# Will this change to a Trainium2 kernel pass its check?

The kernel runs 4 model parts in a row (falcon, t5enc, olmo, t5dec) on the 8 cores of one Trainium2 chip. It is written with Tile and Bass and kept as a source tree under src/, which a build step joins into one file. The check builds it, runs it in the instruction-level simulator with the race detector on, and compares the outputs with a reference. The source before the change passes.

## The change

~~~diff
--- a/src/olmo/plan.py
+++ b/src/olmo/plan.py
@@ -8,7 +8,7 @@
     prob0=32, prob1=33, qh0=35, kh0=35.5, qh1=36, kh1=36.5, wo=168,
     x2T=32, hT=40, part=44,
     wg0=92, wu0=96, wg1=100, wu1=104, wg2=108, wu2=112, wg3=116, wu3=120, wg4=124,
-    wu4=148, wg5=152, wu5=156, wg6=160, wu6=164, wg7=168, wu7=172,
+    wu4=148, wg5=152, wu5=164, wg6=168, wu6=172, wg7=156, wu7=160,
     **{f"wd{k}": 92 + 4 * k for k in range(8)},
     mix_all1=132, part_all0=136,
     late=140,
~~~

## Review

The diff moves wu5, wg6, wu6, wg7 and wu7 in the table of src/olmo/plan.py; nothing else is printed yet. This look asks what the whole table holds, in which unit its numbers are, and which other names lie at the slots 152 to 175.

~~~text
$ cat -n src/olmo/plan.py | sed -n '1,60p'
1	from src.common.arena import X_AT, Plan
2	from src.common.config import CW, D, KB, KD, P, block
3	from src.common.stream import Load, one_row
4	from src.olmo.config import E, F, FT
5	SBUF = dict(
6	    xT=0,
7	    w_q0=32, w_q1=36, w_k0=40, w_k1=44, w_v0=48, w_v1=52, comb=112, ang4=113,
8	    prob0=32, prob1=33, qh0=35, kh0=35.5, qh1=36, kh1=36.5, wo=168,
9	    x2T=32, hT=40, part=44,
10	    wg0=92, wu0=96, wg1=100, wu1=104, wg2=108, wu2=112, wg3=116, wu3=120, wg4=124,
11	    wu4=148, wg5=152, wu5=156, wg6=160, wu6=164, wg7=168, wu7=172,
12	    **{f"wd{k}": 92 + 4 * k for k in range(8)},
13	    mix_all1=132, part_all0=136,
14	    late=140,
15	    gm=29.5,
16	)
17	LANDING = dict(y_all0=4160, y_all1=4160, part_all1=4 * KB, y_own0=544, y_own1=544, ssq_all=512)
18	BANKS = dict(
19	    xt=(4, 5, 6, 7), q=(0, 2), k=(1, 3), v=(4, 5), ang=3, gb=(1, 2), gm=7, st=6,
20	    tot=6, keys=(0, 4), queries=(1, 7), sc=((2, 3), (6, 0)), pt=((4, 1), (4, 5)), mx=((2, 3), (6, 7)),
21	    x2=((0, 1, 2, 3), (6, 7, 4, 5)), y=((4, 5), (6, 7)), gu=range(8),
22	    dn=(((0,), (1,), (2,), (3,)), ((5,), (6,), (7, 2), (5, 3))),
23	    oss=(6, 0), ft=(0, 6), fo=(4, 7),
24	)
25	def plan():
26	    fixed, at = {name: int(at * KB) for name, at in SBUF.items()}, 180 * KB
27	    fixed["mix_all0"] = X_AT["t5dec"]
28	    for name, size in LANDING.items():
29	        fixed[name], at = at, at + size
30	    return Plan(fixed, [(8 * KB, 20 * KB), (at, 204 * KB + 896), (20 * KB, 31 * KB)], BANKS)
31	def half_load(s, n):
32	    m, h = ("w_q", "w_k", "w_v")[n // 2], n % 2
33	    one = s.filled(f"{m}{h}", [P, 8, CW], s.ins[m].rearrange("(h p k) n -> h p k n", p=P, k=8)[h])
34	    s.w |= {(m, 8 * h + k): one.tile[:, k, :] for k in range(8)}
35	    return one
36	def first_loads(s):
37	    ins = s.ins
38	    s.grow, s.gm8, s.ang4 = s.tile("grow", [1, 3, CW]), s.tile("gm8", [8, CW]), s.tile("ang4", [64, 2, 4, 64])
39	    loads = [Load(s.grow, one_row(ins[m]), s.grow[:, j, :]) for j, m in enumerate(("g_qn", "g_kn", "g_a2"))]
40	    loads.append(Load(s.gm8, ins["g_m2"].rearrange("(b c) -> b c", b=8)))
41	    angles = lambda m: ins[m].rearrange("(a b) e -> a b e", b=4)
42	    loads += [Load(s.ang4, angles(m), s.ang4[:, j, :, :]) for j, m in enumerate(("cos", "sin"))]
43	    s.stream.load(loads)
44	def wo_load(s):
45	    one = s.filled("wo", [P, KD, CW], s.ins["w_o"].rearrange("(h e) n -> e h n", e=E))
46	    s.wo = one.tile
47	    return one
48	def ffn_tiles(s):
49	    s.wgu, s.gu_loads = {}, []
50	    views = [s.ins[m].rearrange("(r p i) n -> p r i n", p=P, i=2) for m in ("w_gate", "w_up")]
51	    for r in range(KD // 2):
52	        for j in range(2):
53	            s.gu_loads.append(s.filled(f"w{'gu'[j]}{r}", [P, 2, F], views[j][:, r, :, :]))
54	            s.wgu[j, r] = s.gu_loads[-1].tile
55	    s.down_loads = s.filled_parts("wd", FT, [P, D], lambda k: s.ins["w_down"][block(k), :])
56	    s.wd = [one.tile for one in s.down_loads]
~~~

The table is in KB: wo is at 168, wg6 and wu6 now take 168 and 172, wu5 goes to 164, wg7 and wu7 to 156 and 160. X_AT and "t5dec" point to other stages sharing the arena. This look asks where ffn_tiles, gu_loads, wgu, wo_load and s.wo are used.

~~~text
$ grep -rnE 'ffn_tiles|gu_loads|wgu|wo_load|s\.wo\b|down_loads|X_AT|late\b' src
src/common/arena.py:6:X_AT = {"t5enc": 32 * KB, "olmo": 140 * KB, "olmo own": 31 * KB, "t5dec": 128 * KB}
src/common/attention.py:2:from src.common.pe import accumulate, transposes
src/common/attention.py:4:    return accumulate(nc, ps, [(ident, mask)], stop=False, **how)
src/common/attention.py:17:    return accumulate(nc, out, ((left(b), right(b)) for b in blocks))
src/common/pe.py:2:def accumulate(nc, out, pairs, start=True, stop=True, then=None, **how):
src/common/pe.py:13:        last = accumulate(nc, out(m), ((weight(k, m), x(k)) for k in ks), **how)
src/common/pe.py:38:    return accumulate(nc, ps, ((term.broadcast_to([term.shape[0], P]), ident) for term in terms), **how)
src/common/pe.py:40:    return accumulate(nc, ps, [(ones[0:1, :], row)])
src/common/pe.py:44:        accumulate(nc, ps[:, k : k + 1], [(rows[:, k, :], ones[0:1, 0:1])], start=k == 0, stop=k == n - 1)
src/common/norms.py:2:from src.common.pe import accumulate
src/common/norms.py:32:    return accumulate(nc, ps, ((ones, part) if row else (part, ones) for part in squares))
src/t5dec/stages.py:5:from src.common.pe import accumulate, project_T
src/t5dec/stages.py:25:        accumulate(self.nc, out, pairs, then=self.ex.forget_all, **how)
src/olmo/stages.py:14:from src.olmo.plan import ffn_tiles, first_loads, half_load, plan, wo_load
src/olmo/stages.py:31:    s.stream.load([wo_load(s)])
src/olmo/stages.py:32:    ffn_tiles(s)
src/olmo/stages.py:94:    s.stream.load(s.gu_loads[:2], gate=[s.ssq_all[:]])
src/olmo/stages.py:134:    s.stream.load(s.gu_loads[2:4], after=fill("mixed")[0])
src/olmo/stages.py:143:    s.stream.load(s.gu_loads[4:8], after=fill("rows")[-1])
src/olmo/stages.py:146:    s.stream.load(s.gu_loads[8:])
src/olmo/stages.py:147:    for one in s.down_loads:
src/olmo/stages.py:159:    early, late = range(0, 4), range(4, 8)
src/olmo/stages.py:166:    gate_up_open(s, late)
src/olmo/stages.py:167:    gate_up(s, late, range(0, 4))
src/olmo/stages.py:174:    s.late = s.tile("late", [P, 4, CW], F32)
src/olmo/final.py:4:from src.common.pe import accumulate
src/olmo/final.py:12:    accumulate(s.nc, s.folded[:], pairs, start=half != 1, stop=half != 0)
src/olmo/final.py:17:    gained = lambda: s.nc.vector.tensor_tensor(out=s.late[:, 2 + i, :], in0=y, in1=s.gm[:], op=ALU.mult)
src/olmo/final.py:22:    accumulate(s.nc, total[:], [(s.blk[:], st[:, 0:1])])
src/olmo/final.py:25:    st, t = s.fs[i], s.late[:, 2 + i, :]
src/olmo/final.py:27:        out=out, in0=t, scalar=st[:, 1:2], in1=s.late[:, i, :], op0=ALU.mult, op1=ALU.add
src/olmo/plan.py:1:from src.common.arena import X_AT, Plan
src/olmo/plan.py:14:    late=140,
src/olmo/plan.py:27:    fixed["mix_all0"] = X_AT["t5dec"]
src/olmo/plan.py:44:def wo_load(s):
src/olmo/plan.py:46:    s.wo = one.tile
src/olmo/plan.py:48:def ffn_tiles(s):
src/olmo/plan.py:49:    s.wgu, s.gu_loads = {}, []
src/olmo/plan.py:53:            s.gu_loads.append(s.filled(f"w{'gu'[j]}{r}", [P, 2, F], views[j][:, r, :, :]))
src/olmo/plan.py:54:            s.wgu[j, r] = s.gu_loads[-1].tile
(89 lines in all)
~~~

The plan of src/olmo/plan.py fixes tiles by name with Plan, imported from src/common/arena.py. This look, following the same diff, asks where fixed addresses of this kind are set in the other plans and where SBUF tables are defined in src.

~~~text
$ grep -rnE 'SBUF = |Plan\(|1[4-7][0-9]\b' src
src/common/arena.py:6:X_AT = {"t5enc": 32 * KB, "olmo": 140 * KB, "olmo own": 31 * KB, "t5dec": 128 * KB}
src/common/constants.py:15:        self.nc, self.arena, self.plan = nc, arena, Plan({}, [(CONST_AT, SBUF_BYTES)])
src/t5dec/plan.py:5:SBUF = {
src/t5dec/plan.py:8:    "wck": 56, "wcv": 64, "kT": 72, "v": 176,
src/t5dec/plan.py:9:    "wq": 152, "wv": 160, "wk": 168, "wo": 195, "wcq": 180, "g_a_row": 16, "g_c_row": 203, "g_m_row": 203.5,
src/t5dec/plan.py:10:    "x_squares": 52, "mix1_all": 136, "u1_all": 144, "u2_all": 140, "mix2_all": 188, "outg": 176, "hid_all": 56,
src/t5dec/plan.py:12:    "wg2": 160, "wu2": 165, "wg3": 170, "wu3": 152,
src/t5dec/plan.py:13:    **{f"wd{n}": at for n, at in enumerate((20, 22.5, 25, 27.5, 120, 157, 0, 2.5))},
src/t5dec/plan.py:26:    small = [(124, 128), (148, 152), (192.125, 195), (204, 204.875), (30, 52)]
src/t5dec/plan.py:27:    return Plan(fixed, [(int(lo * KB), int(hi * KB)) for lo, hi in small], BANKS)
src/olmo/plan.py:5:SBUF = dict(
src/olmo/plan.py:8:    prob0=32, prob1=33, qh0=35, kh0=35.5, qh1=36, kh1=36.5, wo=168,
src/olmo/plan.py:11:    wu4=148, wg5=152, wu5=156, wg6=160, wu6=164, wg7=168, wu7=172,
src/olmo/plan.py:14:    late=140,
src/olmo/plan.py:17:LANDING = dict(y_all0=4160, y_all1=4160, part_all1=4 * KB, y_own0=544, y_own1=544, ssq_all=512)
src/olmo/plan.py:30:    return Plan(fixed, [(8 * KB, 20 * KB), (at, 204 * KB + 896), (20 * KB, 31 * KB)], BANKS)
src/falcon/plan.py:3:SBUF = dict(
src/falcon/plan.py:11:    x=92, xn=100, h=108, w_qkv=124, v=148, ka=153, qa=161, pt=169, mix=181, junk=182,
src/falcon/plan.py:13:    w_down1=124, w_down2=140, recv=156, part=168, rest=181,
src/falcon/plan.py:23:    return Plan(fixed, [(189 * KB, 204 * KB)])
src/t5enc/plan.py:9:SBUF = dict(
src/t5enc/plan.py:15:    w_d=164,
src/t5enc/plan.py:47:    return Plan(fixed, [(189 * KB, SSQ), (SSQ + 2 * KB, 204 * KB), *rest], BANKS)
~~~

The greps showed the gate and up loads go in list order: src/olmo/stages.py:94, 134, 143 and 146 load slices 0:2, 2:4, 4:8 and 8 onward, so the moved tiles are in the last. wo_load runs at line 31. This look asks what surrounds the three later loads.

~~~text
$ cat -n src/olmo/stages.py | sed -n '88,166p'
88	    flat = lambda t, dims: t[:].rearrange(f"p {dims}h t -> p {dims}(h t)")
89	    s.ex.exchange(f"heads{i}", flat(s.mix_all[i], "r "), flat(mt, ""), BY_SENDER, group="sends")
90	def attention(s, fill):
91	    act, dve = s.nc.scalar.copy, s.nc.vector.tensor_copy
92	    fill("squares")
93	    qk_scales(s)
94	    s.stream.load(s.gu_loads[:2], gate=[s.ssq_all[:]])
95	    kh = [scale_keys(s, i, s.kr[i]) for i in range(NT)]
96	    qh = [scale_queries(s, i, s.qr[i]) for i in range(NT)]
97	    open_scores(s, 0)
98	    project(s, s.vps[1], "w_v", 1, range(0, 5))
99	    for i in range(NT):
100	        heads_T(s, "keys", kh[i], s.kT, i, dve)
101	        heads_T(s, "queries", qh[i], s.qT, i, act)
102	    scores(s, 0)
103	    open_scores(s, 1)
104	    scores(s, 1)
105	    row_max(s, 0, 0)
106	    row_max(s, 0, 1)
107	    exponentials(s, 0, 0)
108	    exponentials(s, 0, 1)
109	    row_max(s, 1, 0)
110	    project(s, s.vps[1], "w_v", 1, range(5, 11))
111	    s.keep_warm(1, 1)
112	    normalize(s, 0, 0)
113	    normalize(s, 0, 1)
114	    exponentials(s, 1, 0)
115	    row_max(s, 1, 1)
116	    exponentials(s, 1, 1)
117	    probs_T(s, 0)
118	    mt = mix_heads(s, 0)
119	    send_mix(s, 0, mt)
120	    project(s, s.vps[1], "w_v", 1, range(11, KD))
121	    act(s.v[1][:], s.vps[1][:])
122	    s.x2T = s.tile("x2T", [P, KD, T])
123	    s.keep_warm(1, 0)
124	    normalize(s, 1, 0)
125	    normalize(s, 1, 1)
126	    probs_T(s, 1)
127	    mt = mix_heads(s, 1)
128	    send_mix(s, 1, mt)
129	    make_late_constants(s)
130	def output_projection(s, fill, store, share):
131	    s.ys = []
132	    s.ex.reuse("ssq")
133	    x_part(s, 0)
134	    s.stream.load(s.gu_loads[2:4], after=fill("mixed")[0])
135	    store(3)
136	    for i in range(NT):
137	        s.ys.append(o_project(s, i))
138	        s.ex.exchange(f"y{i}", s.y_all[i][:], s.ys[i][:], BY_SENDER, group="sends")
139	    for i in range(NT):
140	        s.ex.broadcast("own_y", s.y_own[i][:], s.ys[i][:], TOKENS, group="sends")
141	    s.ex.arrive("own_y")
142	    s.plan.leave(0)
143	    s.stream.load(s.gu_loads[4:8], after=fill("rows")[-1])
144	    store(4)
145	    store(5)
146	    s.stream.load(s.gu_loads[8:])
147	    for one in s.down_loads:
148	        s.stream.load([one])
149	    x_part(s, 1, (0, 1))
150	    s.ex.hold("y1")
151	    share()
152	def hidden(s):
153	    act, dve = s.nc.scalar.copy, s.nc.vector.tensor_copy
154	    y_norm(s, 0)
155	    see(s.nc.tensor, [s.y_all[0][:]])
156	    x_part(s, 1, (2, 3))
157	    for q, evac in enumerate((act, act, dve, dve)):
158	        y_part(s, 0, q, evac)
159	    early, late = range(0, 4), range(4, 8)
160	    gate_up_open(s, early)
161	    gate_up(s, early, range(0, 4), slice(0, P))
162	    y_norm(s, 1)
163	    for q, evac in enumerate((act, act, dve, dve)):
164	        y_part(s, 1, q, evac)
165	    gate_up(s, early, range(0, 4), slice(P, T))
166	    gate_up_open(s, late)
~~~

The second grep showed src/t5dec/plan.py:8-12 with wq at 152, wv at 160, wk at 168, wg2 at 160, wu3 at 152 and others near the moved slots; whether that stage is before or after olmo is not shown. This look asks how src orders the stages and where gu_loads-like loads of the next stage begin.

~~~text
$ grep -rnE 't5dec|olmo|prefetch|upcoming|first_loads' src
src/main.py:2:from src.olmo.config import input_shard_spec as spec_olmo
src/main.py:4:from src.t5dec.config import input_shard_spec as spec_t5dec
src/main.py:6:SPECS = {"falcon": spec_falcon, "t5enc": spec_t5enc, "olmo": spec_olmo, "t5dec": spec_t5dec}
src/main.py:9:def tile_stack_falcon_t5_olmo_t5dec_kernel(tc, ins, outs):
src/NAME:1:stack_falcon_t5_olmo_t5dec
src/schedule.py:5:from src.olmo import stages as olmo
src/schedule.py:6:from src.t5dec import stages as t5dec
src/schedule.py:8:LAYERS = {"falcon": falcon.Falcon, "t5enc": t5enc.Encoder, "olmo": olmo.Decoder, "t5dec": t5dec.CrossDecoder}
src/schedule.py:14:    ("t5enc", t5enc.hidden, ("olmo", olmo.load_half), ("t5dec", t5dec.load_source)),
src/schedule.py:15:    ("olmo", olmo.early),
src/schedule.py:16:    ("t5enc", t5enc.rows, ("olmo", olmo.transposes)),
src/schedule.py:17:    ("olmo", olmo.load_ahead, ("t5dec", t5dec.load_keys), ("t5enc", t5enc.store)),
src/schedule.py:18:    ("olmo", olmo.queries_keys_values),
src/schedule.py:19:    ("olmo", olmo.attention, ("t5dec", t5dec.fill)),
src/schedule.py:20:    ("olmo", olmo.output_projection, ("t5dec", t5dec.fill), ("t5enc", t5enc.store), ("t5dec", t5dec.share)),
src/schedule.py:21:    ("t5dec", t5dec.early),
src/schedule.py:22:    ("olmo", olmo.hidden),
src/schedule.py:23:    ("olmo", olmo.down_and_rows, ("t5dec", t5dec.fill), ("t5dec", t5dec.early_rest)),
src/schedule.py:24:    ("t5dec", t5dec.load_behind_x),
src/schedule.py:25:    ("t5dec", t5dec.self_attention, *(("olmo", work) for work in (olmo.last_fold, olmo.last_sums, olmo.last_scales, olmo.last_rows))),
src/schedule.py:26:    ("t5dec", t5dec.cross),
src/schedule.py:27:    ("t5dec", t5dec.feed_forward, ("olmo", olmo.last_stores)),
src/common/arena.py:6:X_AT = {"t5enc": 32 * KB, "olmo": 140 * KB, "olmo own": 31 * KB, "t5dec": 128 * KB}
src/t5dec/stages.py:8:from src.t5dec.config import (
src/t5dec/stages.py:11:from src.t5dec.cross import cross_attention
src/t5dec/stages.py:12:from src.t5dec.ffn import down_matmuls, ffn_banks, ffn_hidden, ffn_matmuls
src/t5dec/stages.py:13:from src.t5dec.memory import OWN_TILES, share_tiles, units
src/t5dec/stages.py:14:from src.t5dec.plan import UNIT_BANKS, ffn, first_loads, mem, plan, square, w_down
src/t5dec/stages.py:15:from src.t5dec.project import gained_residual, project_residual, residual_by_token, square_row
src/t5dec/stages.py:16:from src.t5dec.selfatt import (
src/t5dec/stages.py:22:        super().__init__(prog, "t5dec", plan())
src/t5dec/stages.py:39:    st.stream.load(square(st, "wcv") + first_loads(st) + square(st, "wq"))
src/t5dec/cross.py:5:from src.t5dec.config import EPS, HALF, HD, S, UNITS_X, half
src/t5dec/cross.py:6:from src.t5dec.memory import units
src/t5dec/project.py:3:from src.t5dec.config import T
src/t5dec/plan.py:4:from src.t5dec.config import FL, RT
src/t5dec/plan.py:34:def first_loads(st):
src/t5dec/memory.py:5:from src.t5dec.config import RT
src/t5dec/memory.py:6:from src.t5dec.selfatt import gains, own_x_columns
src/t5dec/ffn.py:2:from src.t5dec.config import T
(64 lines in all)
~~~

src/schedule.py:20-24 puts t5dec.early between olmo.output_projection and olmo.hidden, so t5dec work is emitted before hidden reads the gate tiles. src/t5dec/stages.py:39 loads square wq, placed at 152 by src/t5dec/plan.py:9. This look asks in which schedule function that load stands.

~~~text
$ cat -n src/t5dec/stages.py | sed -n '18,80p'
18	    token_inv_rms, x_scales, x_squares, x_transposed,
19	)
20	class CrossDecoder(Layer):
21	    def __init__(self, prog):
22	        super().__init__(prog, "t5dec", plan())
23	        self.unit_banks = self.banks(UNIT_BANKS)
24	    def sum(self, out, pairs, **how):
25	        accumulate(self.nc, out, pairs, then=self.ex.forget_all, **how)
26	    def project(self, out, weight, x, **how):
27	        project_T(self.nc, out, weight, x, then=self.ex.forget_all, **how)
28	def load_source(st, n):
29	    st.stream.load(mem(st, n), desc=SMALL)
30	def load_keys(st):
31	    st.tile("kT", [P, 2, S])
32	    st.tile("v", [P, RT, CW])
33	    st.stream.load(mem(st, OWN_TILES - 1) + square(st, "wck"))
34	def fill(st, place):
35	    return units(st, UNITS_OLMO[place])
36	def share(st):
37	    share_tiles(st)
38	def early(st):
39	    st.stream.load(square(st, "wcv") + first_loads(st) + square(st, "wq"))
40	def early_rest(st, after):
41	    st.stream.load(square(st, "wk"), after=after)
42	def load_behind_x(st):
43	    st.stream.load(square(st, "wv") + square(st, "wo") + square(st, "wcq"), gate=st.prog.next_x.rows)
44	def landing_zones(st):
45	    names = ("mix1_all", "u1_all", "u2_all")
46	    st.mix1_all, st.u1_all, st.u2_all = (st.tile(name, [P, KD, T]) for name in names)
47	    st.mix2_all = st.tile("mix2_all", [P, 2, KD, HALF])
48	    st.rows1, st.rows2 = (st.tile(name, [N_CORES, T], F32) for name in ("rows1", "rows2"))
49	    st.arriving = [st.mix1_all, st.u1_all, st.rows1, st.mix2_all, st.u2_all, st.rows2]
50	    st.ex.land(*st.arriving)
51	    st.ex.reuse("own0", "own1", "y0", "y1", "own_y", "part0", "part03")
52	def flat(t):
53	    return t[:].rearrange("p k t -> p (k t)")
54	def eight_slots(t, n):
55	    return flat(t)[:, 1024 * n : 1024 * n + 1024]
56	def self_attention(st, last_fold, last_sums, last_scales, last_rows):
57	    [st.x] = st.prog.next_x.rows
58	    own_columns(st.nc.gpsimd, st.tile("xs", [P, CW])[:], st.x, st.prog.pid(st.nc.gpsimd))
59	    ssq = x_squares(st)
60	    x_transposed(st)
61	    self_qk(st, "qsT", "wq", act_copy(st))
62	    x_scales(st, ssq)
63	    self_qk(st, "ksT", "wk", dve_scaled(st))
64	    scores = self_scores(st)
65	    prob, sums = self_softmax(st, scores)
66	    self_v(st)
67	    last_fold(0)
68	    pT, rq = self_probT(st, prob, sums)
69	    last_fold(1)
70	    mix1 = self_mix(st, pT, rq)
71	    landing_zones(st)
72	    st.ex.broadcast("self", flat(st.mix1_all), flat(mix1), SPREAD, group="sends")
73	    st.ex.arrive("self", hold=True)
74	    last_sums()
75	    st.ex.reuse("x_next")
76	    st.stream.load(square(st, "wco"), after=units(st, UNITS_B[0])[-1])
77	    last_scales()
78	    last_rows()
79	    units(st, UNITS_B[1])
80	    st.ex.settle("sends")
~~~

src/olmo/plan.py:51-54 makes the tiles wg and wu through s.filled, and the gate_up calls of olmo.hidden (schedule line 22) come later. Some reads stand in a gate_up function named at src/olmo/stages.py:160-167. This look asks in which order src/olmo/ffn.py reads and frees tiles 5 to 7, if it holds that function.

~~~text
$ cat -n src/olmo/ffn.py | sed -n '1,60p'
1	from src.common.config import ACTF, ALU, F32, KD, P, block
2	from src.common.gated import gated_section
3	from src.common.pe import accumulate
4	from src.olmo.config import FT, T
5	def gate_up_open(s, ms):
6	    for m in ms:
7	        s.gu[m] = s.bank("gu", [P, 2, T], n=m)
8	        s.gu_fresh.add(m)
9	def _gate_up_one(s, m, k, j, cols, start):
10	    pair = (s.wgu[j, k // 2][:, k % 2, block(m)], s.x2T[:, k, cols])
11	    return accumulate(s.nc, s.gu[m][:, j, cols], [pair], start=start, stop=k == KD - 1, skip_group_check=True)
12	def gate_up(s, ms, ks, cols=slice(0, T)):
13	    for k in ks:
14	        for m in ms:
15	            for j in range(2):
16	                _gate_up_one(s, m, k, j, cols, m in s.gu_fresh)
17	                s.gu_fresh.discard(m)
18	def finish_hidden(s, ks):
19	    nc = s.nc
20	    s.hT = [s.tile(f"hT{m}", [P, T], key="hT", plus=512 * m) for m in range(FT)]
21	    sg = [s.tile(f"sg{j}", [P, T], F32) for j in range(2)]
22	    weights = [s.wgu[j, r] for r in sorted({k // 2 for k in ks}) for j in range(2)]
23	    done = {("pe", FT): [*weights, s.x2T], ("act", FT): []}
24	    done |= {("mul", m + 1): [s.hT[m], s.gu[m]] for m in range(FT)}
25	    done["mul", FT] += sg
26	    silu = lambda m: nc.scalar.activation(sg[m % 2][:], s.gu[m][:, 0, :], ACTF.Silu)
27	    multiply = lambda m: nc.vector.tensor_tensor(out=s.hT[m][:], in0=s.gu[m][:, 1, :], in1=sg[m % 2][:], op=ALU.mult)
28	    products = lambda m: [_gate_up_one(s, m, k, j, slice(0, T), False) for k in ks for j in range(2)][-1]
29	    gated_section(s.relay, "hidden", done, FT, 2, products, silu, multiply)
30	def down(s, i, n, part=None):
31	    halves = len(s.plan.banks["dn"][i][n])
32	    w = 512 // halves
33	    for c in range(halves) if part is None else (part,):
34	        ps = s.bank("dn", [P, w], n=(i, n, c))
35	        down_sum(s, ps, i, n * 512 + c * w, range(FT))
36	        down_copy(s, ps, i, n, c)
37	def down_sum(s, ps, i, lo, ks):
38	    pairs = ((s.hT[k][:, block(i)], s.wd[k][:, lo : lo + ps.shape[1]]) for k in ks)
39	    accumulate(s.nc, ps[:], pairs, start=ks[0] == 0, stop=ks[-1] == FT - 1)
40	def down_copy(s, ps, i, n, c=0):
41	    w = ps.shape[1]
42	    copy = s.nc.vector.tensor_copy if (n + c) % 2 and i == 0 else s.nc.scalar.copy
43	    copy(s.part[i][n][:, c * w : (c + 1) * w], ps[:])
44	def down_late_last(s, i, ns):
45	    ps = {n: s.bank("dn", [P, 512], n=(i, n, 0)) for n in ns}
46	    for ks in (range(0, 4), range(4, 6), range(6, FT)):
47	        for n in ns:
48	            down_sum(s, ps[n], i, n * 512, ks)
49	            if ks[-1] == FT - 1:
50	                down_copy(s, ps[n], i, n)
~~~

X_AT and Plan come from src/common/arena.py. This look asks how Plan and the arena allocate a fixed tile whose bytes another tile still holds, and which wait or release follows.

~~~text
$ cat -n src/common/arena.py | sed -n '1,80p'
1	from concourse import mybir
2	from src.common.config import BF16, F32, KB, P
3	SBUF_BYTES = 212_480
4	BANK, BANKS = 2048, 8
5	CONST_AT = 209_792
6	X_AT = {"t5enc": 32 * KB, "olmo": 140 * KB, "olmo own": 31 * KB, "t5dec": 128 * KB}
7	def size_of(shape, dtype):
8	    size = mybir.dt.size(dtype)
9	    for n in shape[1:]:
10	        size *= n
11	    return -(-size // 32) * 32
12	class Plan:
13	    def __init__(self, fixed, small, banks=()):
14	        self.fixed, self.free, self.placed = fixed, [list(stretch) for stretch in small], {}
15	        self.banks = dict(banks)
16	        self.asked = set()
17	    def check(self):
18	        entries = {*self.fixed, *(("bank", name) for name in self.banks)}
19	        assert self.asked >= entries, entries - self.asked
20	    def leave(self, n):
21	        self.free[n][0] = self.free[n][1]
22	    def place(self, key, size):
23	        self.asked.add(key)
24	        if key in self.fixed:
25	            return self.fixed[key]
26	        if key not in self.placed:
27	            stretch = next((s for s in self.free if s[0] + size <= s[1]), None)
28	            assert stretch, f"no {size} bytes left for {key}: {self.free}"
29	            self.placed[key] = stretch[0]
30	            stretch[0] += size
31	        return self.placed[key]
32	class Banks:
33	    def __init__(self, arena, order):
34	        self.arena, self.order, self.turn = arena, list(order), 0
35	    def next(self, shape, dtype=F32, name="turn"):
36	        index = self.order[self.turn % len(self.order)]
37	        self.turn += 1
38	        return self.arena.bank(f"{name}_b{index}", index, shape, dtype)
39	class Arena:
40	    def __init__(self, sbuf, psum):
41	        self.sbuf, self.psum = sbuf, psum
42	    def tile(self, plan, name, shape, dtype=BF16, key=None, plus=0, bufs=1):
43	        size = size_of(shape, dtype)
44	        at = plan.place(key or name, size * bufs) + plus
45	        assert shape[0] <= P and at + size * bufs <= SBUF_BYTES, (name, at, size)
46	        return self.sbuf.tile(list(shape), dtype, name=name, offset=at, bufs=bufs)
47	    def bank(self, name, index, shape, dtype=F32):
48	        assert index * BANK + size_of(shape, dtype) <= BANKS * BANK, (name, index)
49	        return self.psum.tile(list(shape), dtype, name=name, offset=BANK * index)
~~~

Plan.place returns offsets, and sbuf.tile takes them, so overlap is left to the tile library. src/t5dec/stages.py:39 loads wq before hidden reads, while src/olmo/ffn.py:22-23 lists the weights of the section's ks under the done entry ("pe", FT). Hazards: wq waiting on wg7, bytes shared, queue blocking. This look asks which weights hidden leaves to the section.

~~~text
$ cat -n src/olmo/stages.py | sed -n '152,215p'
152	def hidden(s):
153	    act, dve = s.nc.scalar.copy, s.nc.vector.tensor_copy
154	    y_norm(s, 0)
155	    see(s.nc.tensor, [s.y_all[0][:]])
156	    x_part(s, 1, (2, 3))
157	    for q, evac in enumerate((act, act, dve, dve)):
158	        y_part(s, 0, q, evac)
159	    early, late = range(0, 4), range(4, 8)
160	    gate_up_open(s, early)
161	    gate_up(s, early, range(0, 4), slice(0, P))
162	    y_norm(s, 1)
163	    for q, evac in enumerate((act, act, dve, dve)):
164	        y_part(s, 1, q, evac)
165	    gate_up(s, early, range(0, 4), slice(P, T))
166	    gate_up_open(s, late)
167	    gate_up(s, late, range(0, 4))
168	    gate_up(s, range(0, 8), range(4, 14))
169	    s.nc.scalar.preload_act_table_set("silu_and_others")
170	    finish_hidden(s, range(14, KD))
171	def down_and_rows(s, fill, load):
172	    s.nc.scalar.preload_act_table_set("natural_log_exp_and_others")
173	    s.ex.reuse("heads0", "heads1")
174	    s.late = s.tile("late", [P, 4, CW], F32)
175	    part = lambda i, n: s.tile(f"part{i}_{n}", [P, 512], key="part", plus=(4 * i + n) * KB)
176	    s.part = [[part(i, n) for n in range(4)] for i in range(NT)]
177	    def send_part(i, n, name, cols=slice(0, 512)):
178	        s.ex.broadcast(name, s.part_all[i][n][:, cols], s.part[i][n][:, cols], TOKENS_STACKED, group="sends")
179	    s.own_ss = {}
180	    down_late_last(s, 0, (0, 1, 2))
181	    for n in range(4):
182	        if n == 3:
183	            down(s, 0, n)
184	        send_part(0, n, "part03" if n == 3 else "part0")
185	    s.ex.arrive("part0")
186	    s.ex.arrive("part03")
187	    for i in range(NT):
188	        own_sums(s, i)
189	        last = own_rows(s, i)
190	    load(last)
191	    for n in range(2):
192	        down(s, 1, n)
193	        send_part(1, n, "part1")
194	    square_rows(s, fold(s, 0), 0)
195	    rows0 = s.tile("rows0", [P, CW])
196	    ps = s.bank("dn", [P, CW], n=(1, 2, 0))
197	    down_sum(s, ps, 1, 2 * 512, range(0, 4))
198	    row_scales(s, 0)
199	    down_sum(s, ps, 1, 2 * 512, range(4, FT))
200	    down_copy(s, ps, 1, 2, 0)
201	    norm_and_add(s, 0, rows0[:])
202	    slots = s.slots = s.mix_all[1][:].rearrange("p r h t -> p r (h t)")
203	    s.nc.gpsimd.memset(slots[0:1, 0, 0:1], 0.0)
204	    rows_to_all(s, rows0[:])
205	    down(s, 1, 2, 1)
206	    send_part(1, 2, "part1")
207	    for c in range(2):
208	        down(s, 1, 3, c)
209	        send_part(1, 3, "part1", block(c, CW))
210	    s.ex.arrive("part1")
211	    fill("last")
212	def last_fold(s, n):
213	    s.last_y = fold(s, 1, n)
214	def last_sums(s):
215	    square_rows(s, s.last_y, 1)
~~~

The arena look did not show any wait: reuse of bytes rests on sbuf.tile. finish_hidden passes done with weights to gated_section, imported from src/common/gated.py at src/olmo/ffn.py:2. This look asks how that section handles those tiles.

~~~text
$ cat -n src/common/gated.py | sed -n '1,70p'
1	def gated_section(relay, name, done, count, depth, products, activate, multiply, scale=None, between=None):
2	    nc, lag = relay.nc, 1 if scale else 0
3	    first = nc.vector if scale else nc.scalar
4	    with relay.section(name, done):
5	        for n in range(count):
6	            relay.step("pe", products(n))
7	        for n in range(count + lag):
8	            if n < count:
9	                if n >= depth:
10	                    relay.wait(first, "mul", n - depth + 1)
11	                relay.wait(first, "pe", n + 1)
12	                if scale:
13	                    relay.step("dve", scale(n))
14	                    relay.wait(nc.scalar, "dve", n + 1)
15	                relay.step("act", activate(n))
16	            if between:
17	                between(n)
18	            if n >= lag:
19	                relay.wait(nc.vector, "act", n - lag + 1)
20	                relay.step("mul", multiply(n - lag))
~~~

gated.py:4 only opens relay.section with done; ffn.py:22-23 puts weights for range(14, KD), so likely wg7 and wu7, in the section after wq's load was emitted. This look asks where section, load and filled are defined and which critical or release calls stand in them.

~~~text
$ grep -rnE 'def (section|step|load|filled|square|see|first_loads|_[a-z_]*)\(|critical|release|dma_start|wait_ge|after|done|class |self_sem|pending' src/common
src/common/handover.py:5:class NextX:
src/common/handover.py:6:    def __init__(self, rows, own=None, sums=None):
src/common/handover.py:23:def _store(tc, pairs, queue=None, **how):
src/common/handover.py:25:        (queue or tc.nc.sync).dma_start(out=out, in_=rows, **how)
src/common/arena.py:12:class Plan:
src/common/arena.py:13:    def __init__(self, fixed, small, banks=()):
src/common/arena.py:32:class Banks:
src/common/arena.py:33:    def __init__(self, arena, order):
src/common/arena.py:39:class Arena:
src/common/arena.py:40:    def __init__(self, sbuf, psum):
src/common/gated.py:1:def gated_section(relay, name, done, count, depth, products, activate, multiply, scale=None, between=None):
src/common/gated.py:4:    with relay.section(name, done):
src/common/stream.py:3:class Load:
src/common/stream.py:4:    def __init__(self, tile, src, out=None):
src/common/stream.py:17:class Stream:
src/common/stream.py:19:    def __init__(self, tc):
src/common/stream.py:24:    def load(self, loads, *, depth=RING, desc=None, gate=(), after=None):
src/common/stream.py:28:        if after is not None:
src/common/stream.py:29:            behind(self.tc, section, after, "leave the DMA engines to what comes first")
src/common/stream.py:34:            last = self.nc.sync.dma_start(out=out, in_=src)
src/common/stream.py:39:        return self.nc.gpsimd.dma_start(out=out, in_=in_)
src/common/stream.py:40:    def _section(self, loads, queue, ring, depth, desc):
src/common/stream.py:45:        count, done = {}, {}
src/common/stream.py:48:            done[sem, count[sem.name]] = [one.tile]
src/common/stream.py:50:        with self.tc.tile_critical(done=done, name="stream"):
src/common/stream.py:54:                    queue.wait_ge(sem, count[sem.name])
src/common/stream.py:56:                queue.dma_start(out=out, in_=src, **how).then_inc(sem, 16)
src/common/order.py:10:def see(engine, aps):
src/common/order.py:12:class Relay:
src/common/order.py:13:    def __init__(self, tc):
src/common/order.py:17:    def section(self, name, done):
src/common/order.py:18:        by_sem = {(self.sems[count], value): tiles for (count, value), tiles in done.items()}
src/common/order.py:19:        with self.tc.tile_critical(name=name, done=by_sem):
src/common/order.py:21:    def step(self, count, inst):
src/common/order.py:24:        engine.wait_ge(self.sems[count], value)
src/common/constants.py:13:class Constants:
src/common/constants.py:14:    def __init__(self, nc, arena):
src/common/constants.py:16:    def _tile(self, name, shape, **how):
src/common/constants.py:26:    def _ident(self):
src/common/constants.py:28:    def _identf(self):
(75 lines in all)
~~~

src/common/stream.py:50 and src/common/order.py:19 showed that both the stream's loads and the hidden section are tile_critical sections with done tiles. Still open: whether a section emitted earlier can wait on a tile that a later section frees. This look asks what docs says of critical sections, their order and their done tiles.

~~~text
$ grep -rnE 'tile_critical|critical section|[Cc]ritical.*(order|wait|release|slot|engine|done)' docs
(library or docs, not printed)
~~~

The docs result pointed to docs/trainium-docs/programming-models/02-tile.md, lines 135 and 522. Whether traced order binds two sections with done was not shown, and stays open. The question is whether the changed kernel blocks there.

## Verdict

1. The change moves five gate and up tiles within the bytes 152 to 176 KB and leaves wg5 at 152. src/olmo/stages.py:146 loads all six in one load call, so the set of bytes it needs, including wo at 168, is unchanged.
2. What changes is the successor. src/t5dec/plan.py:9 puts wq at 152; its likely size is 8 KB (wv follows at 160). Before, wq followed wg5 and wu5; now it follows wg5 and wg7.
3. src/schedule.py:20-22 emits t5dec.early, which loads wq (src/t5dec/stages.py:39), before olmo.hidden.
4. wg5 and wu5 are read by ordinary matmuls in gate_up (src/olmo/stages.py:168, blocks 4 to 13). wg7 is read for blocks 14 on in finish_hidden (line 170), and src/olmo/ffn.py:22-23 frees it by the done entry ("pe", FT) of the section "hidden".
5. src/common/stream.py:50 and src/common/order.py:19 make both sides tile_critical sections. The earlier stream section now needs a slot that the later section frees.
6. wk, after the section (src/schedule.py:23), and wv (line 24) come later and do not have this order problem.
7. Bytes: sbuf.tile receives overlapping offsets, so a lost wait is unlikely but was not read. A stale relay count is open too.
8. The risk that weighs most is step 5: likely each section waits for the other, so a deadlock. The ordering rule for sections with done was not read in full.

Forecast: deadlock.

## The check

~~~text
tile_stack_falcon_t5_olmo_t5dec.py: 50 modules, 3327 lines
E   concourse.bass_interp.DeadlockException: Deadlock detected!
E   Tile wq_22410 (needed by I-26052, InstRemoteWaitInc from src/common/stream.py:50) is waiting for a slot of tag 'offset=155648 bytes=8192 bufs=1 align_bytes=32' of pool 'arena' (bufs=1); live tiles on the bytes of that tag's free slots: wg7_17175.
E   If tiles on the same bytes must be live at the same time, give one of them other bytes, for example with offset= or a larger ring window.
Core 0 deadlocked waiting for tile slot wq_22410 (space=SB, bytes=1048576, tag=Some("offset=155648 bytes=8192 bufs=1 align_bytes=32_arena_95")) in I-26052
(cores stuck: [0]; every core's waits and its program are in check.log)
1 failed
~~~

## Finding the cause

The check answered that the kernel deadlocks in the build: wq, 8192 bytes at offset 155648, waits for live tile wg7. How the section "hidden" gets stuck behind it is not shown. This look, from the path in the message, asks what check.log says of wg7, wq and the waiting engines.

~~~text
$ grep -rnE 'wg7|wq_22410|waiting|I-26052|[Dd]eadlock|live tiles|hidden' check.log
6:Core 0, ins I-26053, InstNoOp from src/common/stream.py:50 deadlocked waiting for instruction I-26052, InstRemoteWaitInc from src/common/stream.py:50 to start in instruction I-26053
7:Core 0, ins I-22412, BassTileCriticalSection from src/common/stream.py:50 deadlocked waiting for instruction I-26053, InstNoOp from src/common/stream.py:50 to start in instruction I-22412
8:Core 0, ins I-22412, BassTileCriticalSection from src/common/stream.py:50 deadlocked waiting for instruction I-26052, InstRemoteWaitInc from src/common/stream.py:50 to start in instruction I-22412
9:Core 0, ins I-22418, InstRemoteWaitInc from src/common/stream.py:50 deadlocked waiting for instruction I-22412, BassTileCriticalSection from src/common/stream.py:50 to start in instruction I-22418
10:Core 0, ins I-22419, InstRemoteWaitInc from src/common/stream.py:50 deadlocked waiting for instruction I-22412, BassTileCriticalSection from src/common/stream.py:50 to start in instruction I-22419
11:Core 0, ins I-22419, InstRemoteWaitInc from src/common/stream.py:50 deadlocked waiting for instruction I-22418, InstRemoteWaitInc from src/common/stream.py:50 to start in instruction I-22419
12:Core 0, ins I-22420, InstRemoteWaitInc from src/common/stream.py:50 deadlocked waiting for instruction I-22412, BassTileCriticalSection from src/common/stream.py:50 to start in instruction I-22420
13:Core 0, ins I-22420, InstRemoteWaitInc from src/common/stream.py:50 deadlocked waiting for instruction I-22419, InstRemoteWaitInc from src/common/stream.py:50 to start in instruction I-22420
14:Core 0, ins I-22421, InstRemoteWaitInc from src/common/stream.py:50 deadlocked waiting for instruction I-22412, BassTileCriticalSection from src/common/stream.py:50 to start in instruction I-22421
15:Core 0, ins I-22421, InstRemoteWaitInc from src/common/stream.py:50 deadlocked waiting for instruction I-22420, InstRemoteWaitInc from src/common/stream.py:50 to start in instruction I-22421
16:Core 0, ins I-22422, InstRemoteWaitInc from src/common/stream.py:50 deadlocked waiting for instruction I-26052, InstRemoteWaitInc from src/common/stream.py:50 to complete in instruction I-22422
17:Core 0, ins I-22422, InstRemoteWaitInc from src/common/stream.py:50 deadlocked waiting for instruction I-22412, BassTileCriticalSection from src/common/stream.py:50 to start in instruction I-22422
18:Core 0, ins I-22422, InstRemoteWaitInc from src/common/stream.py:50 deadlocked waiting for instruction I-22421, InstRemoteWaitInc from src/common/stream.py:50 to start in instruction I-22422
19:Core 0, ins I-26054, InstNoOp from src/common/stream.py:50 deadlocked waiting for instruction I-22412, BassTileCriticalSection from src/common/stream.py:50 to start in instruction I-26054
20:Core 0, ins I-26054, InstNoOp from src/common/stream.py:50 deadlocked waiting for instruction I-22422, InstRemoteWaitInc from src/common/stream.py:50 to start in instruction I-26054
[cut]
~~~

The message names I-26052, an InstRemoteWaitInc from src/common/stream.py:50, the line of the stream's section, as the instruction that needs wq. Which engine the section holds, and what follows it there, was not shown. This look asks how Stream chooses the queue, which loads share one section and where the section is entered.

~~~text
$ cat -n src/common/stream.py | sed -n '1,60p'
1	from src.common.config import P
2	from src.common.order import behind, see
3	class Load:
4	    def __init__(self, tile, src, out=None):
5	        self.tile, self.src, self.out = tile, src, tile[:] if out is None else out
6	    def ends(self):
7	        return self.out, self.src() if callable(self.src) else self.src
8	def by_rows(matrix):
9	    return matrix.rearrange("(p k) c -> p k c", p=P)
10	def by_blocks(matrix):
11	    return matrix.rearrange("(k p) c -> p k c", p=P)
12	def one_row(vector):
13	    return vector.rearrange("(o c) -> o c", o=1)
14	def on_all(vector):
15	    return vector.unsqueeze(0).broadcast_to((P, *vector.shape))
16	SMALL = 1024
17	class Stream:
18	    RING, SIDE = 16, 4
19	    def __init__(self, tc):
20	        self.tc, self.nc = tc, tc.nc
21	        sems = lambda name, count: [tc.alloc_semaphore(f"{name}{n}") for n in range(count)]
22	        self.ring, self.side = sems("ring", self.RING), sems("side", self.SIDE)
23	        self.turn = {id(self.ring): 0, id(self.side): 0}
24	    def load(self, loads, *, depth=RING, desc=None, gate=(), after=None):
25	        if gate:
26	            see(self.nc.sync, gate)
27	        section = self._section(loads, self.nc.sync, self.ring, depth, desc)
28	        if after is not None:
29	            behind(self.tc, section, after, "leave the DMA engines to what comes first")
30	        return section
31	    def load_parts(self, loads):
32	        for one in loads:
33	            out, src = one.ends()
34	            last = self.nc.sync.dma_start(out=out, in_=src)
35	        return last
36	    def aside(self, loads, queue):
37	        return self._section(loads, queue, self.side, self.SIDE, None)
38	    def soft(self, out, in_):
39	        return self.nc.gpsimd.dma_start(out=out, in_=in_)
40	    def _section(self, loads, queue, ring, depth, desc):
41	        first = self.turn[id(ring)]
42	        self.turn[id(ring)] = (first + len(loads)) % depth
43	        turns = [(ring[(first + n) % depth], one) for n, one in enumerate(loads)]
44	        ends = [one.ends() for one in loads]
45	        count, done = {}, {}
46	        for sem, one in turns:
47	            count[sem.name] = count.get(sem.name, 0) + 16
48	            done[sem, count[sem.name]] = [one.tile]
49	        count.clear()
50	        with self.tc.tile_critical(done=done, name="stream"):
51	            section = self.tc.active_crit_inst
52	            for n, ((sem, _), (out, src)) in enumerate(zip(turns, ends)):
53	                if count.get(sem.name):
54	                    queue.wait_ge(sem, count[sem.name])
55	                how = {} if desc is None else dict(max_dma_last_dim=desc)
56	                queue.dma_start(out=out, in_=src, **how).then_inc(sem, 16)
57	                count[sem.name] = count.get(sem.name, 0) + 16
58	        return section
~~~

The section "hidden" is opened through src/common/order.py:17-19. Whether Relay clears its semaphores or links its sections to earlier ones was not shown. This look asks what Relay.section does before, at and after its tile_critical section.

~~~text
$ cat -n src/common/order.py | sed -n '1,50p'
1	from contextlib import contextmanager
2	import concourse.bass as bass
3	from concourse import mybir
4	def behind(tc, later, earlier, reason):
5	    sync = mybir.DependencyInfo(mybir.DependencyClass.Sync, mybir.DependencyReason.DATA)
6	    later = later.ins if isinstance(later, bass.BassInstruction) else later
7	    tc.add_manual_dep(later, earlier.ins.name, sync, reason=reason)
8	def unordered(tc, later, earlier, reason):
9	    tc.declare_no_dep(later.ins, earlier, reason=reason)
10	def see(engine, aps):
11	    return engine.keepalive_nop([engine.lower_ap(ap) for ap in aps])
12	class Relay:
13	    def __init__(self, tc):
14	        self.tc, self.nc = tc, tc.nc
15	        self.sems = {name: tc.alloc_semaphore(f"relay_{name}") for name in ("pe", "act", "dve", "mul")}
16	    @contextmanager
17	    def section(self, name, done):
18	        by_sem = {(self.sems[count], value): tiles for (count, value), tiles in done.items()}
19	        with self.tc.tile_critical(name=name, done=by_sem):
20	            yield self
21	    def step(self, count, inst):
22	        inst.then_inc(self.sems[count], 1)
23	    def wait(self, engine, count, value):
24	        engine.wait_ge(self.sems[count], value)
25	def run(script, steps):
26	    for word in script.split():
27	        steps[word[0]](*map(int, word[1:].split(".")))
~~~

The docs grep pointed to 02-tile.md at lines 118 to 140 on critical sections; the rule for sections with done was left open. This look asks what orders two sections with done when the earlier one needs a slot that the later one frees.

~~~text
$ cat -n docs/trainium-docs/programming-models/02-tile.md | sed -n '114,172p'
(library or docs, not printed)
~~~

check.log answered: the stream section's exit (I-26054) waits for I-26052, so the entry of the section at src/common/order.py:19 likely stands behind the load. This look asks which src/t5dec/plan.py tiles lie on 152 to 176.

~~~text
$ cat -n src/t5dec/plan.py | sed -n '1,60p'
1	from src.common.arena import Plan
2	from src.common.config import CW, D, KB, KD, P
3	from src.common.stream import by_rows, one_row
4	from src.t5dec.config import FL, RT
5	SBUF = {
6	    **{f"{name}{n}": 76 + 4 * n for n in range(4) for name in ("mem", "memT")},
7	    **{f"memT{n}": 4 * n - 16 for n in range(4, RT)},
8	    "wck": 56, "wcv": 64, "kT": 72, "v": 176,
9	    "wq": 152, "wv": 160, "wk": 168, "wo": 195, "wcq": 180, "g_a_row": 16, "g_c_row": 203, "g_m_row": 203.5,
10	    "x_squares": 52, "mix1_all": 136, "u1_all": 144, "u2_all": 140, "mix2_all": 188, "outg": 176, "hid_all": 56,
11	    "wco": 92, "wg0": 100, "wu0": 105, "wg1": 110, "wu1": 115,
12	    "wg2": 160, "wu2": 165, "wg3": 170, "wu3": 152,
13	    **{f"wd{n}": at for n, at in enumerate((20, 22.5, 25, 27.5, 120, 157, 0, 2.5))},
14	    **{f"cs_p{n}": 76 + 2 * n for n in range(4)}, **{f"cs_pT{n}": 84 + 2 * n for n in range(4)},
15	    **{f"{name}{n}": 180 + 0.5 * (3 * n + i) for n in range(5) for i, name in enumerate(("gs", "gl", "us"))},
16	}
17	BANKS = dict(
18	    g_a=5, hT=(4, 5, 6, 7), qsT=2, rsb1=5, ksT=3, ss=(2, 3), vs=1, ss_r=4, ss_p=5, ss_m=4,
19	    v=0, xs=5, g_c=5, g_m=4, o=(2, 3), o_row=4,
20	    qc=(2, 3), rs2=1, cs=((4, 6), (2, 4)), cs_p=((1, 6), (1, 2)), cs_m=(7, 3), cs_x=(0, 6), co=(2, 4), co_row=5,
21	    x2n=(0, 1), ff=(2, 4, 5, 6, 7), ff_up=3, rs3=0, rsb3=1, down=(0, 1),
22	)
23	UNIT_BANKS = (0, 1)
24	def plan():
25	    fixed = {name: int(at * KB) for name, at in SBUF.items()}
26	    small = [(124, 128), (148, 152), (192.125, 195), (204, 204.875), (30, 52)]
27	    return Plan(fixed, [(int(lo * KB), int(hi * KB)) for lo, hi in small], BANKS)
28	def square(st, name):
29	    return [st.filled(name, [P, KD, CW], by_rows(st.ins[name[0] + "_" + name[1:]]))]
30	def row(st, name, width):
31	    return [st.filled(f"{name}_row", [1, width], one_row(st.ins[name]))]
32	def mem(st, n):
33	    return [st.filled(f"mem{n}", [P, D], st.ins["mem"][P * n : P * n + P, :])]
34	def first_loads(st):
35	    return row(st, "g_a", D) + row(st, "g_c", CW) + row(st, "g_m", CW)
36	def ffn(st, n):
37	    slots = lambda src: by_rows(st.ins[src])[:, 4 * n : 4 * n + 4, :]
38	    return [st.filled(f"{name}{n}", [P, 4, FL], slots(src)) for name, src in (("wg", "w_gate"), ("wu", "w_up"))]
39	def w_down(st, parts):
40	    src = by_rows(st.ins["w_down"])
41	    return [st.filled(f"wd{n}", [P, 5, CW], src[:, 5 * n : 5 * n + 5, :]) for n in parts]
~~~

src/t5dec/plan.py:9 showed wq at 152, wv at 160 and wk at 168, and the check message gives wq 8192 bytes, so wq ends at 160. src/schedule.py:22-24 emits wk and wv after olmo.hidden. The patch returns wu5 beside wg5 and puts wg7 and wu7 under wv; the question is whether the build now orders and the check passes.

The build's scheduler reports wq (offset 155648 = 152 * 1024, 8192 bytes) waiting for live tile wg7, which the change put at 156 KB in src/olmo/plan.py:11. The schedule emits t5dec.early, with the wq load (src/t5dec/stages.py:39), before olmo.hidden. In hidden, wg7 is read in finish_hidden (range(14, KD)) and is listed in that section's done, src/olmo/ffn.py:22-23. check.log shows I-26054 of the stream section waiting through I-22422 and I-22412 for I-26052, which needs wq; the entry of the relay section "hidden" likely waits for I-26054 to start. So the release of wg7 stands behind the load that needs its bytes. Before, wg5 and wu5 lay there, read by ordinary matmuls ahead of that section.

~~~diff
--- a/src/olmo/plan.py
+++ b/src/olmo/plan.py
@@ -8,7 +8,7 @@
     prob0=32, prob1=33, qh0=35, kh0=35.5, qh1=36, kh1=36.5, wo=168,
     x2T=32, hT=40, part=44,
     wg0=92, wu0=96, wg1=100, wu1=104, wg2=108, wu2=112, wg3=116, wu3=120, wg4=124,
-    wu4=148, wg5=152, wu5=164, wg6=168, wu6=172, wg7=156, wu7=160,
+    wu4=148, wg5=152, wu5=156, wg6=168, wu6=172, wg7=160, wu7=164,
     **{f"wd{k}": 92 + 4 * k for k in range(8)},
     mix_all1=132, part_all0=136,
     late=140,
~~~

The build likely completes and the check passes: wq at 152 to 160 KB waits for wg5 and wu5, which are read before the section "hidden", while wg7 and wu7 give way to wv, and wg6 and wu6 to wk, both loaded after it.

~~~text
tile_stack_falcon_t5_olmo_t5dec.py: 50 modules, 3327 lines
Relative error of output 0 in the simulator: 4.741e-03
Relative error of output 1 in the simulator: 6.374e-03
Relative error of output 2 in the simulator: 7.225e-03
Relative error of output 3 in the simulator: 8.225e-03
1 passed
~~~

## Why

The change in src/olmo/plan.py put wg7 at 156 KB, inside the 8192 bytes that wq takes from 152 KB. src/schedule.py emits t5dec.early, which loads wq, before olmo.hidden, whose finish_hidden reads wg7 and lists it in done. The build's scheduler stopped with wq waiting for live tile wg7. The printed check.log lines show I-22412 and I-22422 waiting for I-26052, which needs wq; none names a relay section, so what kept the section "hidden" behind that load is inferred. The run with wu5 back at 156, wg7 at 160 and wu7 at 164 passed; it moved three tiles together, so only the message singles out wg7. In these runs, wq's load, emitted before hidden, held over wg5 and wu5, read before finish_hidden, and failed over wg5 and wg7, the latter read in finish_hidden.

Read before the verdict: src/olmo/plan.py:1-60, src/olmo/stages.py:88-166, src/t5dec/stages.py:18-80, src/olmo/ffn.py:1-60, src/common/arena.py:1-80, src/olmo/stages.py:152-215, src/common/gated.py:1-70.
